# Will this change to a Trainium2 kernel pass its check?

The kernel runs 3 model parts in a row (internvit, dcn, santa) on the 8 cores of one Trainium2 chip. It is written with Tile and Bass and kept as a source tree under src/, which a build step joins into one file. The check builds it, runs it in the instruction-level simulator with the race detector on, and compares the outputs with a reference. The source before the change passes.

## The change

~~~diff
--- a/src/common/rows.py
+++ b/src/common/rows.py
@@ -75,11 +75,11 @@
             for c in range(chunks):
                 turn(env, ps[64 * d : 64 * d + 64, c, :], src[:, c, :])
         return ps[:].rearrange("p c d -> p (c d)")
-    def store(self, env, out, cuts):
+    def store(self, env, out, cuts, slots=slice(None)):
         for first, n, row in cuts:
             to = out[row : row + CORES * n, :].rearrange("(q d i) f -> d i q f", d=2, i=n)
             for i in blocks(n):
                 for d in (0, 1):
                     at = 64 * d + first
-                    env.nc.sync.dma_start(out=to[d][i], in_=env.sb[self.name][at + i.start : at + i.stop, :, :])
+                    env.nc.sync.dma_start(out=to[d][i, slots], in_=env.sb[self.name][at + i.start : at + i.stop, slots, :])
 
--- a/src/dcn/flow.py
+++ b/src/dcn/flow.py
@@ -10,19 +10,22 @@
     env.exchange.scatter(sb["dcn_hid1r"][:], sb["dcn_hid1"][:])
     first.cross(env, ring)
     env.exchange.scatter(sb["dcn_x1r"][:], sb["dcn_x1"][:])
+    back.finish_second(env)
     y0 = results.FirstHalfOfY0(env)
-    for q in range(3):
+    for q in (0, 1):
         y0.turn()
         y0.copy(q)
     return y0
-def tokens(env):
+def tokens(env, y0):
     ring, norm = env.banks.ring("dcn"), Norm(env, env.banks.ring("dcn_small"))
     env.stream.enter("dcn_deep2", depth=8, behind="third left")
     rest.deep2(env, ring)
     env.stream.enter("dcn_cross1", depth=8, upto="sa_wdown_4")
+    results.rows_of_y0s_second_half(env)
+    y0.store((0, 1))
     rest.cross1(env, ring, norm)
     deep = rest.deep3(env, ring, {0: [norm.statistics, norm.gain]})
     norm.inverse(MINE)
     norm.scale(MINE)
-    return norm, deep, back.total_second(env)
+    return norm, deep
 
--- a/src/internvit/back.py
+++ b/src/internvit/back.py
@@ -29,9 +29,7 @@
     env.exchange.gather(env.sb["dcn_xT"][:], env.sb["iv_yT0"][:], "R p c t -> S p R c t")
     mlp.down(env, 1, banks)
     send_part(env, 1)
-    warm.keep(env, banks[2], 2, env.sb["iv_hid1_0"][:])
-def total_second(env):
-    return finish.total(env, 1, env.banks.ring("y0_1"))
-def finish_second(env, ps):
-    finish.scale(env, 1, ps)
+    warm.keep(env, banks[2], 5, env.sb["iv_hid1_0"][:])
+def finish_second(env):
+    finish.scale(env, 1, finish.total(env, 1, env.banks.ring("y0_1")))
 
--- a/src/internvit/front.py
+++ b/src/internvit/front.py
@@ -88,7 +88,7 @@
     send_mix(env, 1)
     warm.keep(env, env.banks.ids("iv_warm")[0], 6, env.sb["iv_mixT"][:, 0])
     fold.bias(env, units)
-    warm.keep(env, env.banks.ids("iv_warm")[0], 9, env.sb["iv_mixT"][:, 0])
+    warm.keep(env, env.banks.ids("iv_warm")[0], 13, env.sb["iv_mixT"][:, 0])
     for step in folds:
         step()
 
--- a/src/internvit/plan.py
+++ b/src/internvit/plan.py
@@ -11,8 +11,8 @@
     "iv_mlp": (0, 1, 2, 3, 4, 5),
     "iv_small": (6, 7),
     "iv_second": (6, 7, 4),
-    "y0_0": (6, 7, 0, 1),
-    "y0_1": (0,),
+    "y0_0": (6, 4, 0, 1),
+    "y0_1": (7,),
 }
 def halves(name, shape, dtype, first, last):
     return [Buf(f"{name}{b}", shape, dtype, first[b], last[b]) for b in (0, 1)]
@@ -47,11 +47,11 @@
             Buf(f"iv_k{h}", [128, 1024], BF16, "load", "iv_proj0"),
             Buf(f"iv_max{h}", [128, 4, 65], BF16, "load", "iv_proj0"),
         ]
-    proj, up, down, finish = (("iv_proj0", "iv_proj1"), ("iv_up0", "iv_up1"), ("iv_down0", "iv_down1"), ("iv_finish0", "iv_finish1"))
+    proj, up, down, finish = (("iv_proj0", "iv_proj1"), ("iv_up0", "iv_up1"), ("iv_down0", "iv_down1"), ("iv_finish0", "dcn_first"))
     normed = ("iv_proj0", "iv_down0")
     out += halves("iv_mixr", [128, 8, 64], BF16, ("iv_values", "iv_values"), ("iv_proj0", "iv_up0"))
     out += halves("iv_xb", [128, 8, 64], F32, ("iv_attend0", "iv_attend0"), normed)
-    out += halves("iv_xbb", [128, 8, 64], F32, ("iv_attend0", "iv_attend0"), ("iv_finish0", "sa_norm"))
+    out += halves("iv_xbb", [128, 8, 64], F32, ("iv_attend0", "iv_attend0"), ("iv_finish0", "dcn_first"))
     out += halves("iv_x1", [128, 8, 64], BF16, proj, normed)
     out += halves("iv_c", [128, 8, 64], BF16, proj, normed)
     out += halves("iv_sq", [128, 8, 64], BF16, proj, normed)
@@ -62,6 +62,6 @@
         out += [Buf(f"iv_hid{b}_{m}", [128, 512], BF16, up[b], down[b]) for b in (0, 1)]
     out += halves("iv_part", [128, 8, 8, 64], BF16, down, ("iv_up1", "dcn_deep2"))
     out += halves("iv_recv", [128, 8, 512], BF16, ("iv_proj1", "iv_up1"), finish)
-    out += [Buf("iv_yT0", [128, 8, 64], BF16, "iv_finish0", "dcn_deep2"), Buf("iv_yT1", [128, 8, 64], BF16, "sa_norm", "sa_norm")]
+    out += [Buf("iv_yT0", [128, 8, 64], BF16, "iv_finish0", "dcn_deep2"), Buf("iv_yT1", [128, 8, 64], BF16, "dcn_first", "dcn_cross1")]
     return out
 
--- a/src/results.py
+++ b/src/results.py
@@ -6,7 +6,7 @@
 Y0 = (PairedRows("y0_0", 1024), PairedRows("y0_1", 1024))
 Y1, Y2 = SplitRows("y1", 1024), (Rows("y2", 0, 512), Rows("y2", 64, 512))
 def buffers():
-    out = [Y0[0].landing("dcn_first", "sa_finish"), Y0[1].landing("sa_norm", "sa_finish"), Y0[1].own("sa_norm", "sa_up")]
+    out = [Y0[0].landing("dcn_first", "sa_finish"), Y0[1].landing("dcn_deep2", "sa_finish"), Y0[1].own("dcn_deep2", "sa_norm")]
     for rows in (Y1, Y2[0]):
         out += [rows.landing("sa_norm", "sa_finish"), rows.own("sa_norm", "sa_finish")]
     return out
@@ -21,11 +21,12 @@
         self.turned.append(Y0[0].turn(self.env, self.ring, [xT[:, 2 * q + d] for d in (0, 1)]))
     def copy(self, q):
         self.env.nc.scalar.copy(self.env.sb["y0_0"][:, q, :], self.turned[q])
-    def store(self, after):
+    def store(self, slots):
         for _, rank in arms(self.env.tc, (ENG.SP,)):
             if rank == 0:
-                self.env.nc.sync.keepalive_nop([self.env.nc.sync.lower_ap(self.env.sb[n][:]) for n in after])
-                Y0[0].store(self.env, self.env.outs[0], CUTS[0])
+                if 0 in slots:
+                    Y0[1].store(self.env, self.env.outs[0], CUTS[1])
+                Y0[0].store(self.env, self.env.outs[0], CUTS[0], slice(slots[0], slots[-1] + 1))
 def clear_y2(env):
     for yT in ("sa_yT0", "sa_yT1"):
         env.nc.gpsimd.memset(env.sb[yT][:, :, PAIR:], 0.0)
@@ -36,14 +37,14 @@
 def send_y1(env, y1):
     env.nc.vector.tensor_copy(Y1.slots(env)[0], y1)
     send(env, Y1)
-def turn_second_half_of_y0(env):
+def rows_of_y0s_second_half(env):
     copy_twice(env, Y0[1], Y0[1].turn(env, env.banks.ring("y0_1"), [env.sb["iv_yT1"]]), env.nc.scalar.copy)
+    send(env, Y0[1])
 def send(env, rows):
     env.exchange.send_to_zero(rows.slots(env), rows.whole(env), rows.mine(env))
-def store_rows(env):
+def store_y1(env):
     for _, rank in arms(env.tc, (ENG.SP,)):
         if rank == 0:
-            Y0[1].store(env, env.outs[0], CUTS[1])
             Y1.store(env, env.outs[1], CUTS[0])
 def send_y2(env, half):
     rows = Y2[half]
--- a/src/santa/flow.py
+++ b/src/santa/flow.py
@@ -4,7 +4,7 @@
 from src.internvit import back
 from src.santa import finish, mlp, norm
 from src.santa.config import MINE, OTHERS
-def tokens(env, y0, dcn, deep, total):
+def tokens(env, y0, dcn, deep):
     norm.prepare(env)
     halves = [(slice(4 * g, 4 * g + 4), ps) for g, ps in enumerate(deep)]
     for chunks, ps in halves:
@@ -13,26 +13,28 @@
     env.exchange.gather(env.sb["sa_hall"][:], env.sb["sa_x"][:], "R p c t -> S p R c t")
     env.stream.enter("sa_norm", depth=8, after=["sa_hall"])
     statistics = norm.Statistics(env, env.banks.ring("sa_small"))
+    y0.turn()
     statistics.mean()
-    back.finish_second(env, total)
     y0.turn()
     statistics.variance()
     statistics.send()
-    y0.copy(3)
-    results.turn_second_half_of_y0(env)
+    spread = norm.Spread(env)
     for others in OTHERS:
         dcn.inverse(others)
+    y0.copy(2)
+    y0.copy(3)
+    for i, others in enumerate(OTHERS):
         dcn.scale(others)
         for chunks, ps in halves:
             dcn.join(others, chunks, ps)
+        if i == 0:
+            spread.combine()
+    y0.store((2, 3))
     results.clear_y2(env)
-    y0.store(["sa_hall"])
-def perceptron(env):
+    return spread
+def perceptron(env, spread):
     sb, banks = env.sb, env.banks.ids("sa_up")
-    results.send(env, results.Y0[1])
     warm.keep(env, env.banks.ids("sa_warm")[0], 10, sb["sa_wup_0"][:, 0, 0:512])
-    spread = norm.Spread(env)
-    spread.combine()
     env.tables.use(GELU)
     first = mlp.FirstUnits(env, banks[:3])
     spread.spread(env.banks.ring("sa_spread"))
@@ -40,7 +42,7 @@
     first.finish()
     results.send_y1(env, y1)
     mlp.up(env, banks[3:] + banks[:3], range(3, 8))
-    results.store_rows(env)
+    results.store_y1(env)
     for half in (0, 1):
         mlp.down(env, half, env.banks.ids("sa_down"))
         env.exchange.scatter(sb[f"sa_recv{half}"][:], sb[f"sa_part{half}"][:].rearrange("p s n t -> p s (n t)"))
--- a/src/santa/plan.py
+++ b/src/santa/plan.py
@@ -17,9 +17,9 @@
         Buf("sa_sq", [128, 8, 48], BF16, "sa_norm", "sa_norm"),
         Buf("sa_stats", [1, 2, 48], F32, "sa_norm", "sa_finish"),
         Buf("sa_statsr", [1, 8, 2, 48], F32, "dcn_deep2", "sa_up"),
-        Buf("sa_scratch", [1, 2, 4, 48], F32, "sa_up", "sa_up"),
-        Buf("sa_rows", [1, 2, 4, 48], F32, "sa_up", "sa_up"),
-        Buf("sa_rows_parts", [1, 2, 2, 4, 48], BF16, "sa_up", "sa_up"),
+        Buf("sa_scratch", [1, 2, 4, 48], F32, "sa_norm", "sa_up"),
+        Buf("sa_rows", [1, 2, 4, 48], F32, "sa_norm", "sa_up"),
+        Buf("sa_rows_parts", [1, 2, 2, 4, 48], BF16, "sa_norm", "sa_up"),
         Buf("sa_total", [128, 4, 48], F32, "sa_up", "sa_up"),
         Buf("sa_inv", [128, 4, 48], F32, "sa_up", "sa_up"),
         Buf("sa_coef", [128, 8, 2], F32, "sa_up", "sa_up"),
--- a/src/schedule.py
+++ b/src/schedule.py
@@ -20,7 +20,7 @@
 from src.santa import plan as sa_plan
 from src.santa import weights as sa_weights
 STAGES = ["load", "iv_norm", "iv_values", "iv_attend0", "iv_proj0", "iv_proj1", "iv_up0", "iv_down0"]
-STAGES += ["iv_up1", "iv_finish0", "iv_down1", "dcn_first", "dcn_deep2", "dcn_cross1", "dcn_deep3", "iv_finish1", "dcn_join"]
+STAGES += ["iv_up1", "iv_finish0", "iv_down1", "dcn_first", "dcn_deep2", "dcn_cross1", "dcn_deep3", "dcn_join"]
 STAGES += ["sa_norm", "sa_up", "sa_down", "sa_finish"]
 def run(tc, ins, outs):
     with ExitStack() as stack:
@@ -61,8 +61,8 @@
         back.second_half(env)
         y0 = dcn_flow.columns(env)
     env.order.mark("third left", env.exchange.left)
-    with meet([sb[n][:] for n in ("dcn_hid2s", "dcn_statsr", "sa_hall", "sa_statsr")], 4, "fourth"):
-        sa_flow.tokens(env, y0, *dcn_flow.tokens(env))
-    with meet([sb[n][:] for n in (results.Y0[1].name, results.Y1.name, "sa_recv0", "sa_recv1", results.Y2[0].name)], 6, "fifth"):
-        sa_flow.perceptron(env)
+    with meet([sb[n][:] for n in ("dcn_hid2s", results.Y0[1].name, "dcn_statsr", "sa_hall", "sa_statsr")], 5, "fourth"):
+        spread = sa_flow.tokens(env, y0, *dcn_flow.tokens(env, y0))
+    with meet([sb[n][:] for n in (results.Y1.name, "sa_recv0", "sa_recv1", results.Y2[0].name)], 5, "fifth"):
+        sa_flow.perceptron(env, spread)
 
~~~

## Review

The diff starts the spans of iv_yT1 and of the two y0_1 tiles at dcn_first and dcn_deep2 instead of sa_norm, and removes the stage iv_finish1 from STAGES. This read of src/schedule.py, the file of the last hunk, asks how the stages and the meets are set.

~~~text
$ cat -n src/schedule.py | sed -n '1,70p'
1	from contextlib import ExitStack
2	from src import results
3	from src.common import consts, vectors
4	from src.common.arena import Arena
5	from src.common.banks import Banks
6	from src.common.env import Env
7	from src.common.kinds import ENG, PSUM
8	from src.common.tables import LN_EXP
9	from src.dcn import config as dcn_config
10	from src.dcn import first as dcn_first
11	from src.dcn import flow as dcn_flow
12	from src.dcn import plan as dcn_plan
13	from src.dcn import weights as dcn_weights
14	from src.internvit import back, front, qkv
15	from src.internvit import config as iv_config
16	from src.internvit import plan as iv_plan
17	from src.internvit import weights as iv_weights
18	from src.santa import config as sa_config
19	from src.santa import flow as sa_flow
20	from src.santa import plan as sa_plan
21	from src.santa import weights as sa_weights
22	STAGES = ["load", "iv_norm", "iv_values", "iv_attend0", "iv_proj0", "iv_proj1", "iv_up0", "iv_down0"]
23	STAGES += ["iv_up1", "iv_finish0", "iv_down1", "dcn_first", "dcn_deep2", "dcn_cross1", "dcn_deep3", "iv_finish1", "dcn_join"]
24	STAGES += ["sa_norm", "sa_up", "sa_down", "sa_finish"]
25	def run(tc, ins, outs):
26	    with ExitStack() as stack:
27	        pool = stack.enter_context(tc.tile_pool(name="arena", bufs=1))
28	        psum = stack.enter_context(tc.tile_pool(name="banks", bufs=1, space=PSUM))
29	        weights = iv_weights.weights(ins) + dcn_weights.weights(ins) + sa_weights.weights(ins)
30	        bufs = consts.buffers(STAGES[0], STAGES[-1]) + vectors.buffers(STAGES[0], STAGES[-1])
31	        bufs += iv_plan.buffers() + dcn_plan.buffers() + sa_plan.buffers() + results.buffers()
32	        bufs += [b for w in weights for b in w.buffers()]
33	        env = Env(tc, ins, outs, Arena(pool, STAGES, bufs), Banks(psum, iv_plan.BANKS, dcn_plan.BANKS, sa_plan.BANKS))
34	        env.stream.add(iv_weights.first_loads(ins), weights)
35	        stack.enter_context(tc.manual_schedule(engines={ENG.PE, ENG.Activation, ENG.DVE, ENG.Pool, ENG.SP}))
36	        setup(env)
37	        layers(env)
38	def setup(env):
39	    env.tables.use(LN_EXP)
40	    env.rank.on(env.nc.scalar)
41	    env.stream.enter("load", depth=8, upto="dcn_wc1_15")
42	    iv_weights.early_vectors(env)
43	    qkv.prepare(env)
44	    for page, prefix, names in (
45	        (0, "internvit", iv_config.VECTORS),
46	        (0, "dcn", dcn_config.VECTORS),
47	        (1, "dcn", dcn_config.MORE_VECTORS),
48	        (1, "santa", sa_config.VECTORS),
49	    ):
50	        for v in names:
51	            env.vectors.load(page, f"{prefix}_{v}", env.ins[f"{prefix}_{v}"][:], env.nc.gpsimd)
52	def layers(env):
53	    sb, meet = env.sb, env.exchange.open
54	    units, steps = front.keys_and_values(env)
55	    with meet([sb[n][:] for n in ("iv_mixr0", "iv_mixr1", "iv_h2all0")], 3, "first"):
56	        folds = [lambda: dcn_first.fold(env, "dcn_wd1"), lambda: dcn_first.fold(env, "dcn_wc0"), lambda: dcn_first.bias_plus_one(env)]
57	        front.attention(env, units, steps, folds)
58	    with meet([sb[n][:] for n in ("iv_h2all1", "iv_recv0")], 2, "second"):
59	        back.first_half(env)
60	    with meet([sb[n][:] for n in ("dcn_xT", "iv_recv1", "dcn_hid1r", "dcn_x1r")], 4, "third"):
61	        back.second_half(env)
62	        y0 = dcn_flow.columns(env)
63	    env.order.mark("third left", env.exchange.left)
64	    with meet([sb[n][:] for n in ("dcn_hid2s", "dcn_statsr", "sa_hall", "sa_statsr")], 4, "fourth"):
65	        sa_flow.tokens(env, y0, *dcn_flow.tokens(env))
66	    with meet([sb[n][:] for n in (results.Y0[1].name, results.Y1.name, "sa_recv0", "sa_recv1", results.Y2[0].name)], 6, "fifth"):
67	        sa_flow.perceptron(env)
~~~

The read showed that the stage list feeds Arena and that the meets carry a tile list and a count, but, apart from load at line 41, it did not show where stages are entered. Following Arena and iv_finish1 from src/schedule.py, this grep asks who else names iv_finish1, iv_recv, iv_xbb, iv_yT, total_second, finish_second, y0_1, dcn_small, keepalive_nop or sa_statsr.

~~~text
$ grep -rnE 'iv_finish1|iv_recv|iv_xbb|iv_yT|total_second|finish_second|y0_1|y0_0|dcn_small|keepalive_nop|sa_statsr|sa_small|"sa_norm"' src
src/internvit/proj.py:17:    nc.vector.tensor_add(sb[f"iv_xbb{half}"][:], sb[f"iv_xb{half}"][:], repeat(sb["iv_lsb_m"][:], 2, OWN))
src/internvit/proj.py:25:    xbb, n = env.sb[f"iv_xbb{half}"], CHUNKS // 2
src/internvit/plan.py:14:    "y0_0": (6, 7, 0, 1),
src/internvit/plan.py:15:    "y0_1": (0,),
src/internvit/plan.py:50:    proj, up, down, finish = (("iv_proj0", "iv_proj1"), ("iv_up0", "iv_up1"), ("iv_down0", "iv_down1"), ("iv_finish0", "iv_finish1"))
src/internvit/plan.py:54:    out += halves("iv_xbb", [128, 8, 64], F32, ("iv_attend0", "iv_attend0"), ("iv_finish0", "sa_norm"))
src/internvit/plan.py:64:    out += halves("iv_recv", [128, 8, 512], BF16, ("iv_proj1", "iv_up1"), finish)
src/internvit/plan.py:65:    out += [Buf("iv_yT0", [128, 8, 64], BF16, "iv_finish0", "dcn_deep2"), Buf("iv_yT1", [128, 8, 64], BF16, "sa_norm", "sa_norm")]
src/internvit/finish.py:7:    pairs = [(env.consts.identity[:], env.sb[f"iv_recv{half}"][:, r, :]) for r in range(8)]
src/internvit/finish.py:11:    add_scaled(env, "internvit_ls_m", ps, env.sb[f"iv_xbb{half}"], env.sb[f"iv_yT{half}"], range(CHUNKS))
src/internvit/back.py:6:    env.exchange.scatter(env.sb[f"iv_recv{half}"][:], env.sb[f"iv_part{half}"][:].rearrange("p s n t -> p s (n t)"))
src/internvit/back.py:29:    env.exchange.gather(env.sb["dcn_xT"][:], env.sb["iv_yT0"][:], "R p c t -> S p R c t")
src/internvit/back.py:33:def total_second(env):
src/internvit/back.py:34:    return finish.total(env, 1, env.banks.ring("y0_1"))
src/internvit/back.py:35:def finish_second(env, ps):
src/schedule.py:23:STAGES += ["iv_up1", "iv_finish0", "iv_down1", "dcn_first", "dcn_deep2", "dcn_cross1", "dcn_deep3", "iv_finish1", "dcn_join"]
src/schedule.py:24:STAGES += ["sa_norm", "sa_up", "sa_down", "sa_finish"]
src/schedule.py:58:    with meet([sb[n][:] for n in ("iv_h2all1", "iv_recv0")], 2, "second"):
src/schedule.py:60:    with meet([sb[n][:] for n in ("dcn_xT", "iv_recv1", "dcn_hid1r", "dcn_x1r")], 4, "third"):
src/schedule.py:64:    with meet([sb[n][:] for n in ("dcn_hid2s", "dcn_statsr", "sa_hall", "sa_statsr")], 4, "fourth"):
src/dcn/flow.py:19:    ring, norm = env.banks.ring("dcn"), Norm(env, env.banks.ring("dcn_small"))
src/dcn/flow.py:27:    return norm, deep, back.total_second(env)
src/dcn/plan.py:3:BANKS = {"dcn": (0, 1, 2, 3, 4, 5), "dcn_small": (6, 7), "y1": (3,)}
src/dcn/plan.py:7:        Buf("dcn_xT", [128, 8, 8, 64], BF16, "iv_up1", "sa_norm"),
src/dcn/plan.py:17:        Buf("dcn_pivot", [128, 128], F32, "dcn_cross1", "sa_norm"),
src/dcn/plan.py:19:        Buf("dcn_c", [128, 8, 128], BF16, "dcn_cross1", "sa_norm"),
src/dcn/plan.py:22:        Buf("dcn_stats", [128, 2, 128], F32, "dcn_deep3", "sa_norm"),
src/dcn/plan.py:23:        Buf("dcn_statsr", [128, 2, 128], F32, "dcn_deep2", "sa_norm"),
src/dcn/plan.py:24:        Buf("dcn_hid2", [128, 512], BF16, "dcn_deep2", "sa_norm"),
src/dcn/plan.py:26:        Buf("dcn_scratch", [128, 2, 128], F32, "dcn_deep3", "sa_norm"),
src/dcn/plan.py:27:        Buf("dcn_total", [128, 128], F32, "dcn_deep3", "sa_norm"),
src/dcn/plan.py:28:        Buf("dcn_inv", [128, 128], F32, "dcn_deep3", "sa_norm"),
src/dcn/plan.py:29:        Buf("dcn_t", [128, 8, 128], F32, "dcn_deep3", "sa_norm"),
src/dcn/plan.py:30:        Buf("dcn_u", [128, 8, 128], F32, "dcn_deep3", "sa_norm"),
src/common/stream.py:42:                nc.sync.keepalive_nop([nc.sync.lower_ap(ap) for ap in after])
src/results.py:6:Y0 = (PairedRows("y0_0", 1024), PairedRows("y0_1", 1024))
src/results.py:9:    out = [Y0[0].landing("dcn_first", "sa_finish"), Y0[1].landing("sa_norm", "sa_finish"), Y0[1].own("sa_norm", "sa_up")]
src/results.py:11:        out += [rows.landing("sa_norm", "sa_finish"), rows.own("sa_norm", "sa_finish")]
src/results.py:18:        self.env, self.ring, self.turned = env, env.banks.ring("y0_0"), []
src/results.py:23:        self.env.nc.scalar.copy(self.env.sb["y0_0"][:, q, :], self.turned[q])
(54 lines in all)
~~~

The grep answered where these tiles sit: the spans of the dcn tiles listed here, dcn_xT among them, and of iv_yT1 end at sa_norm. It did not show how Arena places a span. Following Arena from src/schedule.py, this read of src/common/arena.py asks how spans become offsets and whether two overlapping spans can share bytes.

~~~text
$ cat -n src/common/arena.py | sed -n '1,60p'
1	import random
2	from src.common.kinds import size_of
3	ALIGN = 64
4	SMALL = 2048
5	PROLOGUE = 3
6	LIMIT = 207 * 1024
7	class Buf:
8	    def __init__(self, name, shape, dtype, first, last, need=None, early=None):
9	        self.name, self.shape, self.dtype, self.first, self.last = name, list(shape), dtype, first, last
10	        self.need, self.early = need, early
11	    def bytes(self):
12	        n = size_of(self.dtype)
13	        for d in self.shape[1:]:
14	            n *= d
15	        return -(-n // ALIGN) * ALIGN
16	class Plan:
17	    def __init__(self, bufs, stages, seed):
18	        self.at = {s: i for i, s in enumerate(stages)}
19	        self.stages = stages
20	        self.placed, self.offset, self.born = [], {}, {}
21	        fixed, rng = [b for b in bufs if b.first is not None], random.Random(seed)
22	        rng.shuffle(fixed)
23	        weight = {b.name: b.bytes() * rng.uniform(1, 8) for b in fixed}
24	        fixed.sort(key=lambda b: (self.at[b.last] < PROLOGUE, -weight[b.name]))
25	        fits = all(self.put(b, self.at[b.first]) for b in fixed)
26	        born, self.lateness = 0, 0 if fits else float("inf")
27	        for b in bufs if fits else ():
28	            if b.first is None:
29	                tries = range(max(born, self.at[b.early]), self.at[b.need] + 1)
30	                born = next((s for s in tries if self.put(b, s)), len(stages))
31	                self.lateness += born * b.bytes() if born < len(stages) else float("inf")
32	    def put(self, b, born):
33	        last, n = self.at[b.last], b.bytes()
34	        assert born <= last, b.name
35	        busy = sorted((o, o + m) for o, m, lo, hi in self.placed if lo <= last and born <= hi)
36	        gaps, end = [], 0
37	        for o, e in busy + [(LIMIT, LIMIT)]:
38	            if o - end >= n:
39	                gaps.append((end, o))
40	            end = max(end, e)
41	        if not gaps:
42	            return False
43	        small = n < SMALL and b.first is not None
44	        spot = gaps[-1][1] - n if small else gaps[0][0] if b.first is None else min(gaps, key=lambda g: g[1] - g[0])[0]
45	        self.placed.append((spot, n, born, last))
46	        self.offset[b.name], self.born[b.name] = spot, self.stages[born]
47	        return True
48	def best_plan(bufs, stages, tries=200):
49	    plan = min((Plan(bufs, stages, seed) for seed in range(tries)), key=lambda p: p.lateness)
50	    assert plan.lateness < float("inf"), "arena: no plan fits"
51	    return plan
52	class Arena:
53	    def __init__(self, pool, stages, bufs):
54	        self.pool = pool
55	        self.bufs = {b.name: b for b in bufs}
56	        assert len(self.bufs) == len(bufs), "two buffers of one name"
57	        self.plan = best_plan(bufs, stages)
58	        self.tiles = {}
59	    def __getitem__(self, name):
60	        if name not in self.tiles:
~~~

The read answered it: a span is inclusive on both ends, and two spans that meet in time never share bytes, so a clash of bytes in the arena needs a use outside its span or a foreign write before the space is free. From env.exchange.open in src/schedule.py, this grep asks where the meet and send_to_zero are defined.

~~~text
$ grep -rnE 'def (open|send_to_zero|gather|scatter|left|arms|enter|ring|ids|copy_twice|turn|landing|own|mark|total|scale|inverse|join|keep|statistics|gain|cross1|deep2|deep3|combine|send|mean|variance|spread|whole|mine|slots|prepare)|^class |def __init__' src
src/internvit/proj.py:7:def scaled_biases(env):
src/internvit/proj.py:24:def keep(env, half, parts):
src/internvit/proj.py:31:class Norm:
src/internvit/proj.py:32:    def __init__(self, env, half, ring):
src/internvit/proj.py:39:    def scale(self):
src/internvit/norm_in.py:40:class Turned:
src/internvit/norm_in.py:41:    def __init__(self, env, half, ring):
src/internvit/norm_in.py:44:    def turn(self, tiles=range(4)):
src/internvit/norm_in.py:48:    def spread(self):
src/internvit/mlp.py:7:class Up:
src/internvit/mlp.py:8:    def __init__(self, env, half, banks):
src/internvit/front.py:4:class Project:
src/internvit/front.py:5:    def __init__(self, env, half, ring):
src/internvit/front.py:13:    def send(self):
src/internvit/front.py:63:def send_mix(env, half):
src/internvit/finish.py:5:def total(env, half, ring):
src/internvit/finish.py:10:def scale(env, half, ps):
src/internvit/weights.py:22:def own_rows(env):
src/internvit/scores.py:13:class Attention:
src/internvit/scores.py:14:    def __init__(self, env):
src/internvit/scores.py:26:    def turn_maxima(self, u):
src/internvit/scores.py:42:    def gather_values(self, tick):
src/internvit/back.py:5:def send_part(env, half):
src/internvit/back.py:33:def total_second(env):
src/internvit/qkv.py:4:def prepare(env):
src/internvit/qkv.py:15:class Heads:
src/internvit/qkv.py:16:    def __init__(self, env, name, half, ring):
src/internvit/qkv.py:24:class Values:
src/internvit/qkv.py:25:    def __init__(self, env, half, ring):
src/dcn/first.py:8:def own_columns(env):
src/dcn/norm.py:10:class Norm:
src/dcn/norm.py:11:    def __init__(self, env, ring):
src/dcn/norm.py:37:    def statistics(self):
src/dcn/norm.py:52:    def gain(self):
src/dcn/norm.py:55:    def inverse(self, tokens):
src/dcn/norm.py:61:    def scale(self, tokens):
src/dcn/norm.py:68:    def join(self, tokens, chunks, deep):
src/dcn/rest.py:11:def deep2(env, ring):
src/dcn/rest.py:19:def cross1(env, ring, norm):
src/dcn/rest.py:35:def deep3(env, ring, between):
(148 lines in all)
~~~

The grep was cut before src/common, so the meet was not shown; it did show inverse, scale and join in src/dcn/norm.py, which the sa_flow hunk reorders. That is one hazard: both OTHERS groups now run inverse before either scale, so this read asks which tiles inverse writes and scale and join read, per token group.

~~~text
$ cat -n src/dcn/norm.py | sed -n '1,80p'
1	from src.common import halves
2	from src.common.kinds import ACT, ALU, repeat
3	from src.common.tokens import OWN
4	from src.dcn.config import CHUNKS, EPS
5	MINE = CHUNKS // 2
6	FIRST = MINE // 2
7	def sides(ap):
8	    dims = " ".join("abc"[: len(ap.shape) - 2])
9	    return ap.rearrange(f"p {dims} (s t) -> p {dims} s t", t=OWN)
10	class Norm:
11	    def __init__(self, env, ring):
12	        self.env, self.nc, self.sb = env, env.nc, env.sb
13	        self.means, self.squares = ring.next([128, 2, 2 * OWN]), ring.next([128, 2 * OWN])
14	        self.c, self.sq = self.sb["dcn_c"], self.sb["dcn_sq"]
15	    def product(self, ps, chunks):
16	        z = self.sb["dcn_z"][:, : chunks.stop - chunks.start]
17	        self.nc.vector.tensor_mul(z, ps[:], self.sb["dcn_pair"][:, chunks].rearrange("p m s t -> p m (s t)"))
18	        return z
19	    def first(self, ps):
20	        z = self.product(ps, slice(0, FIRST))
21	        self.nc.vector.tensor_add(self.sb["dcn_x2"][:], z, self.sb["dcn_x1own"][:, :FIRST])
22	    def pivot(self):
23	        nc, sb, pivot, out = self.nc, self.sb, self.sb["dcn_pivot"], self.means[:, 0, :]
24	        for m in range(FIRST):
25	            nc.tensor.matmul(out, self.env.consts.mean[FIRST * 128][:], sb["dcn_x2"][:, m, :], start=m == 0, stop=m == FIRST - 1)
26	        nc.scalar.copy(pivot[:], out)
27	        nc.vector.tensor_sub(sb["dcn_x1p"][:], sb["dcn_x1own"][:, FIRST:], repeat(pivot[:], 1, MINE - FIRST))
28	    def rest(self, ps, chunks):
29	        z = self.product(ps, chunks)
30	        self.nc.vector.tensor_add(self.c[:, chunks], z, self.sb["dcn_x1p"][:, chunks.start - FIRST : chunks.stop - FIRST])
31	        self.square(chunks)
32	    def center_first(self):
33	        self.nc.vector.tensor_sub(self.c[:, :FIRST], self.sb["dcn_x2"][:], repeat(self.sb["dcn_pivot"][:], 1, FIRST))
34	        self.square(slice(0, FIRST))
35	    def square(self, chunks):
36	        self.nc.scalar.activation(self.sq[:, chunks], self.c[:, chunks], ACT.Square)
37	    def statistics(self):
38	        nc, sb, weights = self.nc, self.sb, self.env.consts.mean[MINE * 128][:]
39	        mean, stats, ss = self.means[:, 1, :], sb["dcn_stats"], sb["dcn_ss"]
40	        for m in range(FIRST, MINE):
41	            if m == FIRST + 2:
42	                self._squares(range(0, m), weights)
43	            nc.tensor.matmul(mean, weights, self.c[:, m, :], start=m == FIRST, stop=m == MINE - 1)
44	        self._squares(range(FIRST + 2, MINE), weights)
45	        nc.vector.tensor_add(stats[:, 0, :], mean, sb["dcn_pivot"][:])
46	        nc.scalar.activation(ss[:], mean, ACT.Square)
47	        nc.vector.tensor_sub(stats[:, 1, :], self.squares[:], ss[:])
48	        self.env.exchange.swap(sb["dcn_statsr"][:], stats[:])
49	    def _squares(self, chunks, weights):
50	        for m in chunks:
51	            self.nc.tensor.matmul(self.squares[:], weights, self.sq[:, m, :], start=m == 0, stop=m == MINE - 1)
52	    def gain(self):
53	        g = self.env.vectors.spread("dcn_g_n", 2 * OWN)
54	        self.nc.vector.tensor_mul(self.c[:], self.c[:], g)
55	    def inverse(self, tokens):
56	        view = lambda name: sides(self.sb[name][:])
57	        mine, other, scratch = (view(n)[:, :, :, tokens] for n in ("dcn_stats", "dcn_statsr", "dcn_scratch"))
58	        total, pivot = view("dcn_total")[:, :, tokens], view("dcn_pivot")[:, :, tokens]
59	        halves.combine(self.env, view("dcn_inv")[:, :, tokens], total, scratch, mine, other, EPS)
60	        self.nc.vector.scalar_tensor_tensor(total, total, 0.5, pivot, ALU.mult, ALU.subtract)
61	    def scale(self, tokens):
62	        mean, inv = (sides(self.sb[f"dcn_{n}"][:])[:, :, tokens] for n in ("total", "inv"))
63	        c, t, u = (sides(self.sb[f"dcn_{n}"][:])[:, :, :, tokens] for n in "ctu")
64	        g = repeat(repeat(self.env.vectors.cols("dcn_g_n"), 2, 2), 3, len(range(OWN)[tokens]))
65	        self.nc.vector.tensor_mul(u, repeat(mean, 1, MINE), g)
66	        self.nc.vector.tensor_sub(t, c, u)
67	        self.nc.vector.tensor_mul(u, t, repeat(inv, 1, MINE))
68	    def join(self, tokens, chunks, deep):
69	        u, y1 = (sides(self.sb[name][:])[:, chunks, :, tokens] for name in ("dcn_u", "dcn_y1"))
70	        self.nc.vector.tensor_add(y1, u, sides(deep[:])[:, :, :, tokens])
~~~

That read closed the inverse and scale reorder: total, inv and scratch are sliced by tokens, lines 57-63. It opened another hazard: Norm takes squares from dcn_small (6, 7) at line 13, before rows_of_y0s_second_half takes y0_1 (7,). From env.banks.ring and the meet, this grep asks how src/common takes banks and counts arrivals.

~~~text
$ grep -rnE 'class Banks|class Ring|def ring|def ids|def next|\.tile\(|class Exchange|def open|def send_to_zero|def swap|def scatter|def gather|semaphore|wait_ge|def arms|def mark|def copy_twice|class PairedRows|class Stream|def enter' src/common
src/common/arena.py:62:            self.tiles[name] = self.pool.tile(b.shape, b.dtype, name=name, tag=name, offset=self.plan.offset[name])
src/common/banks.py:3:class Banks:
src/common/banks.py:15:        return self.pool.tile(list(shape), dtype, name=f"bank{bank}_{self.taken}", tag=f"bank{bank}", offset=bank * BANK_BYTES)
src/common/banks.py:16:    def ids(self, use):
src/common/banks.py:18:    def ring(self, use):
src/common/banks.py:20:class Ring:
src/common/banks.py:23:    def next(self, shape, dtype=F32):
src/common/stream.py:18:class Stream:
src/common/stream.py:21:        self.sems = [env.tc.alloc_semaphore(f"stream{i}") for i in range(RING)]
src/common/stream.py:30:    def enter(self, stage, depth=1, behind=None, after=(), upto=None):
src/common/stream.py:45:                    nc.sync.wait_ge(*flying[-depth])
src/common/order.py:6:    def mark(self, name, inst):
src/common/routes.py:11:def arms(tc, engines=(ENG.Pool,)):
src/common/rows.py:58:class PairedRows:
src/common/exchange.py:4:class Exchange:
src/common/exchange.py:8:    def open(self, landing, transfers, stream):
src/common/exchange.py:19:    def next_sem(self):
src/common/exchange.py:27:    def gather(self, out, mine, pattern="R p f -> S p R f"):
src/common/exchange.py:29:    def scatter(self, out, mine, pattern="R p S f -> S p R f"):
src/common/exchange.py:31:    def swap(self, landing, mine, slots=False):
src/common/exchange.py:37:    def send_to_zero(self, slots, whole, mine):
src/common/pipeline.py:8:        self.made = env.tc.alloc_semaphore("groups_made")
src/common/pipeline.py:9:        self.cooked = env.tc.alloc_semaphore("groups_cooked")
src/common/pipeline.py:10:        self.empty = {e: env.tc.alloc_semaphore(f"groups_emptied_{e}") for e in ("act", "dve")}
src/common/pipeline.py:20:                    nc.tensor.wait_ge(*last[i - len(tiles)])
src/common/pipeline.py:27:                engines["dve" if g.cook else g.engine].wait_ge(made, i + 1)
src/common/pipeline.py:34:                    nc.vector.wait_ge(self.cooked, cooked - 1)
src/common/pipeline.py:36:                    nc.vector.wait_ge(empty["dve"], counts["dve"])
src/common/pipeline.py:38:                    nc.scalar.wait_ge(self.cooked, cooked)
~~~

The grep pointed to src/common/banks.py:15 for the bank tile, taken under a tag per bank, and to src/common/exchange.py for the meet; it did not show when the tile is made. The open hazard is bank 7. This read of src/common/exchange.py asks which semaphores the counts 5 and 5 set.

~~~text
$ cat -n src/common/exchange.py | sed -n '1,60p'
1	from contextlib import contextmanager
2	from src.common.rank import CORES, GROUP
3	from src.common.routes import Route, arms
4	class Exchange:
5	    def __init__(self, tc):
6	        self.tc, self.cc, self.left = tc, None, None
7	    @contextmanager
8	    def open(self, landing, transfers, stream):
9	        with self.tc.collective(replica_groups=GROUP, shared_outs=landing, sems=transfers + 1, stream=stream) as self.cc:
10	            self.used, self.sources, self.counted = 0, [], 0
11	            yield
12	            assert self.used == transfers, (self.used, transfers)
13	            if len(self.sources) > self.counted:
14	                self.leave()
15	    def leave(self):
16	        new, self.counted = self.sources[self.counted :], len(self.sources)
17	        inc = len(new) * self.tc.nc.gpsimd.remote_dma_broadcast_local_sem_inc
18	        self.left = self.cc.wait_inc(self.cc.sems[0], inc, acquire_for_writing=new, block_collective=True)
19	    def next_sem(self):
20	        self.used += 1
21	        return self.cc.sems[self.used]
22	    def _broadcast(self, out, mine, **form):
23	        sem = self.next_sem()
24	        inc = self.cc.remote_dma_broadcast_einops(out, mine, remote_sem=sem, local_sem=self.cc.sems[0], **form)
25	        self.sources.append(mine)
26	        self.cc.wait_inc(sem, inc, acquire=[out])
27	    def gather(self, out, mine, pattern="R p f -> S p R f"):
28	        self._broadcast(out, mine, repeat=pattern)
29	    def scatter(self, out, mine, pattern="R p S f -> S p R f"):
30	        self._broadcast(out, mine, rearrange=pattern)
31	    def swap(self, landing, mine, slots=False):
32	        sem = self.next_sem()
33	        for arm, rank in arms(self.tc):
34	            to, out = Route(arm, rank ^ 1), landing[:, rank % 2, :] if slots else landing
35	            self.cc.remote_dma(out, mine, remote_sem=sem, pid=to.pid, routing_id=to.routing_id, dma_engine_mask=to.engines)
36	            self.cc.wait_inc(sem, Route(arm, rank, rank ^ 1).engines.bit_count(), acquire=[landing])
37	    def send_to_zero(self, slots, whole, mine):
38	        sem = self.next_sem()
39	        for arm, rank in arms(self.tc):
40	            to = Route(arm, 0)
41	            if rank:
42	                self.cc.remote_dma(slots[rank], mine, remote_sem=sem, pid=to.pid, routing_id=to.routing_id, dma_engine_mask=to.engines)
43	            else:
44	                arrivals = sum(Route(arm, 0, sender).engines.bit_count() for sender in range(1, CORES))
45	                self.cc.wait_inc(sem, arrivals, acquire=[whole])
~~~

The counts are closed: line 12 asserts used == transfers, and the diff names five landings for the fourth meet and moves one send out of the fifth. Line 45 announces the arrivals for whole, and the send at line 42 names no local_sem for the own tile. Following banks.py:15, this grep asks when a bank tile is made, and which banks sa_small, sa_spread and y0_1 take.

~~~text
$ grep -rnE '"bank|self\.taken|ring\.next|self\.pool\.tile|BANKS = |"sa_(small|spread|up|down|warm)": |banks\.ring|return self\.take|def (take|next|ring|ids|__getitem__)|self\.at\b|self\.turn = |ring = ' src
src/internvit/proj.py:13:    ps = ring.next([128, CHUNKS, OWN], BF16)
src/internvit/proj.py:34:        self.columns = ColumnNorm(env, x1, ring.next([128, 2, OWN]), inv, c, sq, EPS)
src/internvit/norm_in.py:43:        self.pairs = [ring.next([128, 2, 512], BF16) for _ in range(CHUNKS // 2)]
src/internvit/front.py:8:        self.ps.append(self.ring.next([128, 4, 64]))
src/internvit/front.py:22:    turns, mms = env.banks.ring("iv_turned"), env.banks.ring("iv_qkv")
src/internvit/front.py:25:    units.plain = env.banks.ring("iv_early_scores")
src/internvit/front.py:61:        units.plain = env.banks.ring("iv_scores")
src/internvit/plan.py:3:BANKS = {
src/internvit/fold.py:7:    ps = ring.next([128, 4])
src/internvit/finish.py:6:    ps = ring.next([128, CHUNKS, OWN])
src/internvit/scores.py:16:        self.plain, self.shifted, self.mixed = (env.banks.ring(f"iv_{use}") for use in ("scores", "shifted", "mixed"))
src/internvit/scores.py:57:    def next(self, shape, dtype=F32):
src/internvit/back.py:9:    second, up = Project(env, 1, env.banks.ring("iv_second")), mlp.Up(env, 0, banks)
src/internvit/back.py:28:    finish.scale(env, 0, finish.total(env, 0, env.banks.ring("iv_small")))
src/internvit/back.py:34:    return finish.total(env, 1, env.banks.ring("y0_1"))
src/internvit/qkv.py:18:        sb, self.ps = env.sb, ring.next([128, 512])
src/internvit/qkv.py:26:        self.env, self.half, self.ps = env, half, ring.next([128, 4, 128])
src/schedule.py:28:        psum = stack.enter_context(tc.tile_pool(name="banks", bufs=1, space=PSUM))
src/dcn/first.py:22:    ps = ring.next([128, 8, 64])
src/dcn/norm.py:13:        self.means, self.squares = ring.next([128, 2, 2 * OWN]), ring.next([128, 2 * OWN])
src/dcn/flow.py:7:    ring, sb = env.banks.ring("dcn"), env.sb
src/dcn/flow.py:19:    ring, norm = env.banks.ring("dcn"), Norm(env, env.banks.ring("dcn_small"))
src/dcn/plan.py:3:BANKS = {"dcn": (0, 1, 2, 3, 4, 5), "dcn_small": (6, 7), "y1": (3,)}
src/dcn/rest.py:12:    ps, hid2 = ring.next([128, 4, PAIR]), env.sb["dcn_hid2"][:]
src/dcn/rest.py:24:        ps = ring.next([128, chunks.stop - chunks.start, PAIR])
src/dcn/rest.py:40:            deep.append(ring.next([128, 4, PAIR]))
src/common/arena.py:18:        self.at = {s: i for i, s in enumerate(stages)}
src/common/arena.py:24:        fixed.sort(key=lambda b: (self.at[b.last] < PROLOGUE, -weight[b.name]))
src/common/arena.py:25:        fits = all(self.put(b, self.at[b.first]) for b in fixed)
src/common/arena.py:29:                tries = range(max(born, self.at[b.early]), self.at[b.need] + 1)
src/common/arena.py:33:        last, n = self.at[b.last], b.bytes()
src/common/arena.py:59:    def __getitem__(self, name):
src/common/arena.py:62:            self.tiles[name] = self.pool.tile(b.shape, b.dtype, name=name, tag=name, offset=self.plan.offset[name])
src/common/banks.py:5:        self.pool, self.taken = pool, 0
src/common/banks.py:9:    def take(self, bank, shape, dtype=F32):
src/common/banks.py:14:        self.taken += 1
src/common/banks.py:15:        return self.pool.tile(list(shape), dtype, name=f"bank{bank}_{self.taken}", tag=f"bank{bank}", offset=bank * BANK_BYTES)
src/common/banks.py:16:    def ids(self, use):
src/common/banks.py:18:    def ring(self, use):
src/common/banks.py:22:        self.banks, self.ids, self.turn = banks, ids, 0
(70 lines in all)
~~~

The grep showed rings taken by name but not sa_small or sa_spread, nor when a bank tile is made: Norm keeps squares from dcn_small (6, 7), and the y0_1 turn at bank 7 comes before the statistics that write squares. From banks.py:9-22, this read asks whether a take makes its tile at once and frees the older one.

~~~text
$ cat -n src/common/banks.py | sed -n '1,40p'
1	from src.common.kinds import F32, size_of
2	BANK_BYTES, COUNT = 2048, 8
3	class Banks:
4	    def __init__(self, pool, *plans):
5	        self.pool, self.taken = pool, 0
6	        self.plan = {use: ids for plan in plans for use, ids in plan.items()}
7	        assert len(self.plan) == sum(map(len, plans)), "two uses of one name"
8	        assert all(0 <= i < COUNT for ids in self.plan.values() for i in ids)
9	    def take(self, bank, shape, dtype=F32):
10	        n = size_of(dtype)
11	        for d in shape[1:]:
12	            n *= d
13	        assert n <= BANK_BYTES
14	        self.taken += 1
15	        return self.pool.tile(list(shape), dtype, name=f"bank{bank}_{self.taken}", tag=f"bank{bank}", offset=bank * BANK_BYTES)
16	    def ids(self, use):
17	        return self.plan[use]
18	    def ring(self, use):
19	        return Ring(self, self.plan[use])
20	class Ring:
21	    def __init__(self, banks, ids):
22	        self.banks, self.ids, self.turn = banks, ids, 0
23	    def next(self, shape, dtype=F32):
24	        bank = self.ids[self.turn % len(self.ids)]
25	        self.turn += 1
26	        return self.banks.take(bank, shape, dtype)
~~~

Lines 9-15 and 23-26 answered it: next calls take, which makes the tile at once at line 15 and frees nothing itself, so squares is taken at bank 7 and the y0_1 turn takes bank 7 again before squares is written. From pool.tile at line 15, this grep in docs asks what Tile does when a slot's older tile is used after the newer one.

~~~text
$ grep -rnE '[Dd]eadlock|same (tag|slot|offset)|older tile|previous tile|released? (when|after|once)|last (use|access)|lifetime|overlapping (tile|offset)|rotat' docs
(library or docs, not printed)
~~~

The grep pointed to docs/trainium-docs/programming-models/02-tile.md, lines 48-62 and 206: tiles placed by offset may overlap, and the wait is tied to a tile's first write. Bank 7 still hangs on that rule. This read of that file asks what decides order for overlapping tiles, when taken or when first written.

~~~text
$ cat -n docs/trainium-docs/programming-models/02-tile.md | sed -n '40,66p'
(library or docs, not printed)
~~~

By line 48 of that page, a tile placed by offset holds back its first write until every tile that was written before it on the same bytes has been used for the last time, so squares untouched on bank 7 blocks nothing if its first write follows the turn's copy. From norm.Spread and sa_small in the diff, this grep asks which tiles combine, Spread and Statistics use.

~~~text
$ grep -rnE 'BANKS|"sa_(small|spread|up)"|sa_(scratch|rows|rows_parts|total|inv|statsr|stats|sq|hall|coef|ones)"|"[a-z_]*(rows|scratch|stats|total|inv)[a-z_]*"|combine|ring|class |def |tensor_(copy|sub)' src/santa/norm.py
5:def tokens(env, chunks=slice(None)):
7:def prepare(env):
9:        env.nc.vector.tensor_copy(env.sb["sa_x"][:, :, PAIR + i], env.vectors.cols(f"santa_{name}"))
10:def gain(env, chunks):
14:class Statistics:
15:    def __init__(self, env, ring):
17:        self.means, self.squares = (ring.next([128, 2, OWN]) for _ in range(2))
19:    def mean(self):
20:        x, c, sq = tokens(self.env), self.sb["sa_c"][:], self.sb["sa_sq"][:]
23:        self.nc.vector.tensor_sub(c.rearrange("p m (s t) -> p m s t", s=2), x, repeat(self.means[:], 1, HALF))
25:    def variance(self):
26:        stats = self.sb["sa_stats"]
29:            self.nc.tensor.matmul(out, self.weights, self.sb["sa_sq"][:, m, :], start=m == 0, stop=m == HALF - 1)
32:    def send(self):
33:        self.env.exchange.gather(self.sb["sa_statsr"][:], self.sb["sa_stats"][:], "R p k t -> S p R k t")
34:class Spread:
35:    def __init__(self, env):
37:        self.rows, self.parts = self.sb["sa_rows"], self.sb["sa_rows_parts"]
38:    def combine(self):
39:        mine, other = (self.sb["sa_statsr"][:, h::2].rearrange("p q k t -> p k q t") for h in (0, 1))
40:        halves.combine(self.env, self.rows[:, 0], self.rows[:, 1], self.sb["sa_scratch"][:], mine, other, EPS)
42:        self.nc.vector.tensor_copy(high, self.rows[:])
43:        self.nc.vector.tensor_sub(low, self.rows[:], high)
44:    def spread(self, ring):
45:        ps = ring.next([128, 2, 4, PAIR])
49:        self.nc.vector.tensor_copy(self.sb["sa_inv"][:], ps[:, 0])
50:        self.nc.vector.tensor_copy(self.sb["sa_total"][:], ps[:, 1])
~~~

The grep showed that combine and Spread use sa_statsr, sa_rows, sa_rows_parts and sa_scratch; it did not show the banks of sa_small. Still open are those banks, the reuse of the own tile of y0_1, and whether a plan fits. The question for the check is whether any of these stops the kernel.

## Verdict

1. The change finishes the second half of y0 in dcn_first, sends it in the fourth meet, and runs combine between the two OTHERS joins.
2. Memory weighs most. arena.py:32-47 keeps inclusive spans apart. The dcn scratch, total, inv, t and u end at sa_norm (dcn/plan.py:26-30); combine (santa/norm.py:38-43) writes sa_scratch, sa_rows and sa_rows_parts. The diff starts these three at sa_norm, so they share no bytes with the former. Closed.
3. Both inverses before either scale: total, inv and scratch are sliced by tokens (dcn/norm.py:55-67). Closed.
4. Bank 7: squares is taken first (dcn/norm.py:13), the y0_1 turn second. The documented wait follows first writes, and squares is first written in statistics, after the turn and its copy in program order. No cycle.
5. Counts: exchange.py:12 and 19-21 give each transfer its own semaphore; four plus one is five, six minus one is five. Closed.
6. SP on rank 0 waits for y0_1 arrivals at the first store; the cross1 stream is entered before it. A block is unlikely.
7. Open: sa_small was not read. If squares lay on bank 0, the third turn, copied late, would block variance. Also open: the send of y0_1's own tile names no local_sem (exchange.py:42), though that tile stays reserved through sa_norm, and whether some plan fits. Each is weighed as unlikely.

Forecast: passes.

## The check

~~~text
tile_stack_internvit_dcn_santa.py: 51 modules, 1701 lines
Relative error of output 0 in the simulator: 3.244e-03
Relative error of output 1 in the simulator: 5.148e-03
Relative error of output 2 in the simulator: 5.715e-03
1 passed
~~~

## What the pass rests on

The check passed, so the three open hazards did not fire; its output does not show why. The diff now leaves the third y0 turn uncopied through mean, variance and both inverses, and the fourth through variance and both inverses, so their banks matter. From sa_small in src/santa/flow.py, this read of src/santa/plan.py asks which banks sa_small takes.

~~~text
$ cat -n src/santa/plan.py | sed -n '1,34p'
1	from src.common.arena import Buf
2	from src.common.kinds import BF16, F32
3	BANKS = {"sa_warm": (7,), "sa_up": (6, 1, 2, 4, 5, 0, 3), "sa_spread": (7,), "sa_down": (0, 1, 2, 3, 4, 5), "sa_small": (6, 7), "sa_total": (6, 7), "y2": (4, 5)}
4	def buffers():
5	    out = [Buf(f"sa_hid_{m}", [128, 192], BF16, "sa_up", "sa_down") for m in range(8)]
6	    out += [Buf(f"sa_pre_{m}", [128, 4, 48], F32, "sa_up", "sa_up") for m in range(8)]
7	    for half in (0, 1):
8	        out += [
9	            Buf(f"sa_part{half}", [128, 8, 4, 48], BF16, "sa_down", "sa_finish"),
10	            Buf(f"sa_recv{half}", [128, 8, 192], BF16, "sa_norm", "sa_finish"),
11	            Buf(f"sa_yT{half}", [128, 4, 64], BF16, "sa_norm", "sa_finish"),
12	        ]
13	    return out + [
14	        Buf("sa_x", [128, 8, 50], BF16, "dcn_deep3", "sa_finish"),
15	        Buf("sa_hall", [128, 8, 8, 50], BF16, "dcn_deep2", "sa_up"),
16	        Buf("sa_c", [128, 8, 48], BF16, "sa_norm", "sa_norm"),
17	        Buf("sa_sq", [128, 8, 48], BF16, "sa_norm", "sa_norm"),
18	        Buf("sa_stats", [1, 2, 48], F32, "sa_norm", "sa_finish"),
19	        Buf("sa_statsr", [1, 8, 2, 48], F32, "dcn_deep2", "sa_up"),
20	        Buf("sa_scratch", [1, 2, 4, 48], F32, "sa_norm", "sa_up"),
21	        Buf("sa_rows", [1, 2, 4, 48], F32, "sa_norm", "sa_up"),
22	        Buf("sa_rows_parts", [1, 2, 2, 4, 48], BF16, "sa_norm", "sa_up"),
23	        Buf("sa_total", [128, 4, 48], F32, "sa_up", "sa_up"),
24	        Buf("sa_inv", [128, 4, 48], F32, "sa_up", "sa_up"),
25	        Buf("sa_coef", [128, 8, 2], F32, "sa_up", "sa_up"),
26	    ]
~~~

The statistics stand between the third y0 turn and its copy. From the grep of src/santa/norm.py, this read asks which engines write and read means and squares, and in what order the instructions stand.

~~~text
$ cat -n src/santa/norm.py | sed -n '1,52p'
1	from src.common import halves
2	from src.common.kinds import repeat
3	from src.dcn.norm import sides
4	from src.santa.config import EPS, HALF, MINE, OWN, PAIR
5	def tokens(env, chunks=slice(None)):
6	    return sides(env.sb["dcn_y1"][:])[:, chunks, :, MINE]
7	def prepare(env):
8	    for i, name in enumerate(("g_m", "b_m")):
9	        env.nc.vector.tensor_copy(env.sb["sa_x"][:, :, PAIR + i], env.vectors.cols(f"santa_{name}"))
10	def gain(env, chunks):
11	    g = repeat(repeat(env.vectors.cols("santa_g_m")[:, chunks], 2, 2), 3, OWN)
12	    out = env.sb["sa_x"][:, chunks, 0:PAIR].rearrange("p m (s t) -> p m s t", s=2)
13	    env.nc.vector.tensor_mul(out, tokens(env, chunks), g)
14	class Statistics:
15	    def __init__(self, env, ring):
16	        self.env, self.nc, self.sb = env, env.nc, env.sb
17	        self.means, self.squares = (ring.next([128, 2, OWN]) for _ in range(2))
18	        self.weights = env.consts.mean[HALF * 128][:]
19	    def mean(self):
20	        x, c, sq = tokens(self.env), self.sb["sa_c"][:], self.sb["sa_sq"][:]
21	        for m in range(HALF):
22	            self.nc.tensor.matmul(self.means[:], self.weights, x[:, m], start=m == 0, stop=m == HALF - 1)
23	        self.nc.vector.tensor_sub(c.rearrange("p m (s t) -> p m s t", s=2), x, repeat(self.means[:], 1, HALF))
24	        self.nc.vector.tensor_mul(sq, c, c)
25	    def variance(self):
26	        stats = self.sb["sa_stats"]
27	        for m in range(HALF):
28	            out = self.squares[:].rearrange("p s t -> p (s t)")
29	            self.nc.tensor.matmul(out, self.weights, self.sb["sa_sq"][:, m, :], start=m == 0, stop=m == HALF - 1)
30	        for i, ps in enumerate((self.means, self.squares)):
31	            self.nc.scalar.copy(stats[:, i, :], ps[0:1].rearrange("p s t -> p (s t)"))
32	    def send(self):
33	        self.env.exchange.gather(self.sb["sa_statsr"][:], self.sb["sa_stats"][:], "R p k t -> S p R k t")
34	class Spread:
35	    def __init__(self, env):
36	        self.env, self.nc, self.sb = env, env.nc, env.sb
37	        self.rows, self.parts = self.sb["sa_rows"], self.sb["sa_rows_parts"]
38	    def combine(self):
39	        mine, other = (self.sb["sa_statsr"][:, h::2].rearrange("p q k t -> p k q t") for h in (0, 1))
40	        halves.combine(self.env, self.rows[:, 0], self.rows[:, 1], self.sb["sa_scratch"][:], mine, other, EPS)
41	        high, low = self.parts[:, 0], self.parts[:, 1]
42	        self.nc.vector.tensor_copy(high, self.rows[:])
43	        self.nc.vector.tensor_sub(low, self.rows[:], high)
44	    def spread(self, ring):
45	        ps = ring.next([128, 2, 4, PAIR])
46	        for i in (0, 1):
47	            rhs = self.parts[:, i].rearrange("p k q t -> p (k q t)")
48	            self.nc.tensor.matmul(ps[:].rearrange("p k q t -> p (k q t)"), self.env.consts.ones[:], rhs, start=i == 0, stop=i == 1)
49	        self.nc.vector.tensor_copy(self.sb["sa_inv"][:], ps[:, 0])
50	        self.nc.vector.tensor_copy(self.sb["sa_total"][:], ps[:, 1])
~~~

Line 3 gave sa_small banks 6 and 7, so means sits at 6 and squares at 7; in variance the scalar engine reads both at line 31, before the later scalar copies of y0. This read of src/results.py asks whether each turn takes the next bank of y0_0, so the third takes the third entry.

~~~text
$ cat -n src/results.py | sed -n '12,32p'
12	    return out
13	def copy_twice(env, rows, ps, first):
14	    first(rows.mine(env), ps)
15	    env.nc.vector.tensor_copy(rows.slots(env)[0], ps)
16	class FirstHalfOfY0:
17	    def __init__(self, env):
18	        self.env, self.ring, self.turned = env, env.banks.ring("y0_0"), []
19	    def turn(self):
20	        q, xT = len(self.turned), self.env.sb["dcn_xT"]
21	        self.turned.append(Y0[0].turn(self.env, self.ring, [xT[:, 2 * q + d] for d in (0, 1)]))
22	    def copy(self, q):
23	        self.env.nc.scalar.copy(self.env.sb["y0_0"][:, q, :], self.turned[q])
24	    def store(self, slots):
25	        for _, rank in arms(self.env.tc, (ENG.SP,)):
26	            if rank == 0:
27	                if 0 in slots:
28	                    Y0[1].store(self.env, self.env.outs[0], CUTS[1])
29	                Y0[0].store(self.env, self.env.outs[0], CUTS[0], slice(slots[0], slots[-1] + 1))
30	def clear_y2(env):
31	    for yT in ("sa_yT0", "sa_yT1"):
32	        env.nc.gpsimd.memset(env.sb[yT][:, :, PAIR:], 0.0)
~~~

Still unknown are the writer of a turn and whether the tile is taken at the turn. From PairedRows, which the grep placed at src/common/rows.py:58, this read asks how the tile is taken.

~~~text
$ cat -n src/common/rows.py | sed -n '1,80p'
1	from src.common.arena import Buf
2	from src.common.kinds import BF16, P
3	from src.common.rank import CORES
4	from src.common.transpose import turn
5	def blocks(n):
6	    return [slice(i, min(i + 32, n)) for i in range(0, n, 32)]
7	class Rows:
8	    def __init__(self, name, at, width):
9	        self.name, self.width, self.at = name, width, slice(at, at + 64)
10	    def landing(self, first, last):
11	        return Buf(self.name, [P, CORES, self.width], BF16, first, last)
12	    def own(self, first, last):
13	        return Buf(f"{self.name}_own", [P, self.width], BF16, first, last)
14	    def mine(self, env):
15	        return env.sb[f"{self.name}_own"][self.at, :]
16	    def whole(self, env):
17	        return env.sb[self.name][self.at, :, :]
18	    def slots(self, env):
19	        return [env.sb[self.name][self.at, rank, :] for rank in range(CORES)]
20	    def turn(self, env, ring, src):
21	        chunks = src.shape[1]
22	        ps = ring.next([P, chunks, P], BF16)
23	        for c in range(chunks):
24	            turn(env, ps[self.at, c, :], src[:, c, :])
25	        return ps[self.at].rearrange("p c d -> p (c d)")
26	    def store(self, env, out, piece, n, queues):
27	        cols = out.rearrange("(q i) (h k f) -> k h i q f", i=n, h=2, k=2)[piece]
28	        for i in blocks(n):
29	            for h in (0, 1):
30	                rows = env.sb[self.name][self.at.start + i.start : self.at.start + i.stop, h::2, :]
31	                queues[h % len(queues)].dma_start(out=cols[h][i], in_=rows)
32	class SplitRows:
33	    def __init__(self, name, width):
34	        self.name, self.width = name, width
35	    def landing(self, first, last):
36	        return Buf(self.name, [P, CORES, self.width], BF16, first, last)
37	    def own(self, first, last):
38	        return Buf(f"{self.name}_own", [P, self.width], BF16, first, last)
39	    def mine(self, env):
40	        return env.sb[f"{self.name}_own"][:]
41	    def whole(self, env):
42	        return env.sb[self.name][:]
43	    def slots(self, env):
44	        return [env.sb[self.name][:, rank, :] for rank in range(CORES)]
45	    def turn(self, env, ring, src):
46	        ps = ring.next([P, self.width // P, P], BF16)
47	        for c in range(self.width // P):
48	            turn(env, ps[:, c, :], src[:, c, :])
49	        return ps[:].rearrange("p c d -> p (c d)")
50	    def store(self, env, out, cuts):
51	        for first, n, row in cuts:
52	            to = out[row : row + CORES * n, :].rearrange("(q s i) f -> s i q f", s=2, i=n)
53	            for i in blocks(n):
54	                for s in (0, 1):
55	                    at = 64 * s + first
56	                    rows = env.sb[self.name][at + i.start : at + i.stop, :, :].rearrange("i (q h) f -> i q (h f)", h=2)
57	                    env.nc.sync.dma_start(out=to[s][i], in_=rows)
58	class PairedRows:
59	    def __init__(self, name, width):
60	        self.name, self.width = name, width
61	    def landing(self, first, last):
62	        return Buf(self.name, [P, CORES // 2, self.width], BF16, first, last)
63	    def own(self, first, last):
64	        return Buf(f"{self.name}_own", [P // 2, self.width], BF16, first, last)
65	    def mine(self, env):
66	        return env.sb[f"{self.name}_own"][:]
67	    def whole(self, env):
68	        return env.sb[self.name][:]
69	    def slots(self, env):
70	        return [env.sb[self.name][rank % 2 * 64 : rank % 2 * 64 + 64, rank // 2, :] for rank in range(CORES)]
71	    def turn(self, env, ring, sources):
72	        chunks = self.width // P
73	        ps = ring.next([len(sources) * 64, chunks, P], BF16)
74	        for d, src in enumerate(sources):
75	            for c in range(chunks):
76	                turn(env, ps[64 * d : 64 * d + 64, c, :], src[:, c, :])
77	        return ps[:].rearrange("p c d -> p (c d)")
78	    def store(self, env, out, cuts, slots=slice(None)):
79	        for first, n, row in cuts:
80	            to = out[row : row + CORES * n, :].rearrange("(q d i) f -> d i q f", d=2, i=n)
~~~

Lines 18-21 of src/results.py and line 73 of src/common/rows.py answered it: each turn takes the next entry of y0_0, the third bank 0. These lines do not show the engine that writes a turn. This patch moves the third turn to bank 7, that of squares; the question is whether the build can still order the statistics.

The third y0 turn is written before the statistics but copied by the scalar engine after them. Bank 0 is not in sa_small (6, 7), so neither means nor squares has to wait for that copy. On bank 7, the first matmul into squares must wait for the last use of the turn, the scalar copy(2). On the scalar engine copy(2) stands behind the copy of squares at src/santa/norm.py:31, which needs that matmul. The cycle should stop Tile's scheduler at the build, where the old order, with copy(2) in dcn_first, had none.

~~~diff
--- a/src/internvit/plan.py
+++ b/src/internvit/plan.py
@@ -11,7 +11,7 @@
     "iv_mlp": (0, 1, 2, 3, 4, 5),
     "iv_small": (6, 7),
     "iv_second": (6, 7, 4),
-    "y0_0": (6, 4, 0, 1),
+    "y0_0": (6, 4, 7, 1),
     "y0_1": (7,),
 }
 def halves(name, shape, dtype, first, last):
~~~

Deadlock at the build is likely: Tile's scheduler should report instructions or tile slots that wait on each other around bank 7, with the squares matmul of the santa statistics held by the scalar copy of the third y0 turn.

~~~text
tile_stack_internvit_dcn_santa.py: 51 modules, 1701 lines
E   concourse.bass_interp.DeadlockException: Deadlock detected!
E   Tile bank7_140_5394 (needed by I-5442, InstMatmult from src/santa/norm.py:29) is waiting for a slot of tag 'bank7' of pool 'banks' (bufs=1); all of that tag's slots are held by bank7_141_5395.
E   If the tiles on a line above must be live at the same time, raise bufs= for their tag or give some of them another tag.
E   If tiles on the same bytes must be live at the same time, give one of them other bytes, for example with offset= or a larger ring window.
Core 0 deadlocked waiting for tile slot bank7_140_5394 (space=PSUM, bytes=262144, tag=Some("bank7_banks_98")) in I-5442
(cores stuck: [0]; every core's waits and its program are in check.log)
1 failed
~~~

## Why

In the changed src/santa/flow.py, the third y0 turn is taken right after means and squares, before mean(), and copied after variance() and both OTHERS inverses. Its bank, 0 in y0_0 (6, 4, 0, 1), lies outside sa_small (6, 7), and the check passed. With only this turn moved to bank 7, the build stopped with a deadlock: the squares matmul at src/santa/norm.py:29 needed a slot for bank7_140_5394, while bank7_141_5395 held it. The scalar copy of the turn stood behind the scalar copy of squares at line 31, which reads what that matmul writes. The runs isolate this bank choice, but not the new spans, the y0_1 send or the meet counts. In these runs, a y0 turn taken before variance and copied after it held on a bank outside sa_small and failed on the bank of squares.

Read before the verdict: src/schedule.py:1-70, src/common/arena.py:1-60, src/dcn/norm.py:1-80, src/common/exchange.py:1-60, src/common/banks.py:1-40, docs/trainium-docs/programming-models/02-tile.md:40-66.
